# Will this change to a Trainium2 kernel pass its check?

The kernel runs 3 model parts in a row (mamba780, stable3, mt5d) on the 8 cores of one Trainium2 chip. It is written with Tile and Bass and kept as a source tree under src/, which a build step joins into one file. The check builds it, runs it in the instruction-level simulator with the race detector on, and compares the outputs with a reference. The source before the change passes.

## The change

~~~diff
--- a/src/common/clock.py
+++ b/src/common/clock.py
@@ -1,10 +1,11 @@
 from src.common.arena import BF16
 COLUMNS = 256
-def warm(g, bank, count):
+def warm(g, bank, count, behind=None):
     k, out = g.consts, g.arena.bank(bank)[:, :COLUMNS]
-    for _ in range(count):
+    if behind is not None:
+        g.nc.tensor.matmul(out, k.ident[:], behind[:, 0, :128].unsqueeze(1).to_broadcast([128, 2, 128]), start=True, stop=True)
+    for _ in range(count - 1):
         g.nc.tensor.matmul(out, k.ident[:], k.ones32[:].bitcast(BF16), start=True, stop=True)
-    if count:
-        g.pe.up(g.nc.tensor.matmul(out, k.ident[:], k.ones32[:].bitcast(BF16), start=True, stop=True))
-        g.finished(k.ident, k.ones32, g.arena.pairs[bank // 2])
+    g.pe.up(g.nc.tensor.matmul(out, k.ident[:], k.ones32[:].bitcast(BF16), start=True, stop=True))
+    g.finished(k.ident, k.ones32, g.arena.pairs[bank // 2], *(() if behind is None else (behind,)))
 
--- a/src/mamba780/norm.py
+++ b/src/mamba780/norm.py
@@ -1,5 +1,6 @@
 from concourse import mybir
 from src.common.arena import BF16
+from src.common.clock import warm
 from src.mamba780 import config as c
 Act, Alu = mybir.ActivationFunctionType, mybir.AluOpType
 def norm(g, p, at):
@@ -16,6 +17,7 @@
             nc.vector.wait_ge(*at.early)
         gain = p.g_a[:, 6 * half:6 * half + 6].unsqueeze(2).to_broadcast([128, 6, 128])
         at.xt = dve.up(nc.vector.tensor_tensor(p.xt[:, 6 * half:6 * half + 6, :], ps[:, :768].rearrange("p (k t) -> p k t", k=6), gain, Alu.mult))
+    warm(g, 5, 6)
     nc.scalar.wait_ge(*at.x)
     squares = act.up(nc.scalar.activation(p.junk[:], p.x[:], Act.Square, accum_out=p.ssq[:]))
     nc.scalar.wait_ge(pool.sem, at.ready["ident"])
--- a/src/schedule.py
+++ b/src/schedule.py
@@ -24,14 +24,14 @@
     with g.section("mamba in"):
         at.x = g.stream.vectors("m_x", nc.scalar, [(m.x, m.x[:], ins["mamba780_x"][:, :])])
         at.early = g.stream.vectors("m_early", nc.scalar, m_load.early(m, ins))
+        at.rows = g.stream.vectors("rows", nc.scalar, g.vectors.loads)
         at.pid = nc.sync.partition_id()
+        at.late = g.stream.vectors("m_late", nc.sync, m_load.late(m, ins, at.pid))
         at.w_pair = g.stream.vectors("m_pair", nc.sync, m_load.pair(m, ins))
         m_load.gate(g, m, ins, at)
-        at.late = g.stream.vectors("m_late", nc.sync, m_load.late(m, ins, at.pid))
-        at.rows = g.stream.vectors("rows", nc.sync, g.vectors.loads)
         m_load.weights(g, m, ins, at, at.pid)
         s_load.cache(g, s.k, ins["stable3_k_past"], range(1))
-        g.stream.vectors("s_vectors", nc.sync, s_load.vectors(s, ins))
+        s_vectors = g.stream.vectors("s_vectors", nc.sync, s_load.vectors(s, ins))
         s_load.cache(g, s.k, ins["stable3_k_past"], range(1, 12))
         s_load.projections(g, s, ins)
         switch(g, LOG_EXP)
@@ -39,9 +39,11 @@
         at.cleared = links.clear(g, m)
         queries.clear(g, s)
         masks.masks(g, s, at)
+        s_norm.constants(g, s, s_vectors)
         conv.diagonals(g, m, at, range(3, 5), at.early, 7)
         m_norm.norm(g, m, at)
         decay.steps(g, m, at)
+        warm(g, 5, 4)
         switch(g, EXP_TANH)
         conv.diagonals(g, m, at, range(0, 3), at.late, 6)
         at.pair = conv.conv(g, m, at, m.w_pair, at.w_pair, (3, 2), (4, 5))
@@ -51,8 +53,11 @@
         links.links(g, m, at)
         conv.skips(g, m, at)
         at.val = conv.conv(g, m, at, m.w_val, at.w_val, (0, 3), (6, 7))
+        warm(g, 5, 5)
         links.weighted(g, m, at)
+        warm(g, 5, 3)
         mix.mix(g, m, at)
+        warm(g, 5, 3)
         mix.parts(g, m, at)
         switch(g, LOG_EXP)
     x.deal(m.every[:].bitcast(INT32), m.mine[:].bitcast(INT32), "R p S c -> S p R c")
@@ -69,7 +74,9 @@
     with g.section("attention"):
         own = s_load.residual(g, s, m.y0, nc.gpsimd.partition_id())
         s_norm.stats(g, s, at, m.y0)
+        warm(g, 2, 14, m.y0)
         s_norm.norm(g, s, at, m.y0)
+        warm(g, 2, 4)
         project.project(g, s, at)
         v_loads = s_load.cache(g, s.v, ins["stable3_v_past"], range(8))
         nc.sync.wait_ge(*own)
@@ -79,12 +86,12 @@
         t_load.heads(g, ins, at.pid, ("w_q", "w_k", "w_v"), (t.wq, t.wk, t.wv))
         s_load.rest_weights(g, s, ins, at.pid)
         values.clear(g, s, at)
-        project.turn(g, s, at, 0)
+        project.turn(g, s, at)
+        project.product(g, s, at)
         queries.queries(g, s, at)
         scores.scores(g, s, at, 0)
         scored = [at.scored]
-        project.turn(g, s, at, 1)
-        project.product(g, s, at)
+        project.spread(g, s, at)
         softmax.new_scores(g, s, at)
         scores.rows(g, s, at, 0, scored[0])
         scores.scores(g, s, at, 1)
--- a/src/stable3/norm.py
+++ b/src/stable3/norm.py
@@ -2,24 +2,31 @@
 from src.common.arena import BF16
 from src.stable3 import config as c
 Act, Alu, Axis = mybir.ActivationFunctionType, mybir.AluOpType, mybir.AxisListType
+def constants(g, p, ticket):
+    nc, pool = g.nc, g.pool
+    nc.gpsimd.wait_ge(*ticket)
+    pool.up(nc.gpsimd.tensor_scalar(p.turn[:, 1, :c.ROT], p.turn[:, 1, :c.ROT], -1.0, None, Alu.mult))
+    pool.up(nc.gpsimd.tensor_copy(p.gain[:], p.gb[:]))
+    g.finished(p.turn, p.gain, p.gb)
 def stats(g, p, at, y0):
     nc, k, act, dve, pool = g.nc, g.consts, g.act, g.dve, g.pool
     x = y0[:].rearrange("p r c -> p (r c)")
-    at.sin = pool.up(nc.gpsimd.tensor_scalar(p.turn[:, 1, :c.ROT], p.turn[:, 1, :c.ROT], -1.0, None, Alu.mult))
-    at.gain = pool.up(nc.gpsimd.tensor_copy(p.gain[:], p.gb[:]))
     sums = at.arrived = dve.up(nc.vector.tensor_reduce(p.sums[:], x.rearrange("p (i c) -> p i c", i=3), Axis.X, Alu.add))
     nc.vector.wait_ge(dve.sem, sums)
     mean = dve.up(nc.vector.scalar_tensor_tensor(p.sums[:], p.sums[:], 1.0, p.weights[:], Alu.mult, Alu.mult, accum_out=p.mean[:]))
-    nc.scalar.wait_ge(dve.sem, mean)
     for i, span in enumerate((slice(0, c.REPEAT), slice(c.REPEAT, c.INNER))):
-        squares = act.up(nc.scalar.activation(p.h[:, span], x[:, span], Act.Square, bias=p.mean[:], accum_out=p.sq[:, i:i + 1]))
+        squares = act.up(nc.scalar.activation(p.h[:, span], x[:, span], Act.Square, accum_out=p.sq[:, i:i + 1]))
+    nc.vector.wait_ge(dve.sem, mean)
+    square = dve.up(nc.vector.tensor_tensor(p.mean2[:], p.mean[:], p.mean[:], Alu.mult))
     nc.vector.wait_ge(act.sem, squares)
     var = dve.up(nc.vector.scalar_tensor_tensor(p.var[:], p.sq[:, 0:1], 2.0, p.sq[:, 1:2], Alu.mult, Alu.add))
+    nc.vector.wait_ge(dve.sem, var)
+    var = dve.up(nc.vector.scalar_tensor_tensor(p.var[:], p.var[:], 1.0 / c.D, p.mean2[:], Alu.mult, Alu.subtract))
     nc.scalar.wait_ge(dve.sem, var)
-    log = act.up(nc.scalar.activation(p.log[:], p.var[:], Act.Ln, scale=1.0 / c.D, bias=k.eps6[:]))
+    log = act.up(nc.scalar.activation(p.log[:], p.var[:], Act.Ln, bias=k.eps6[:]))
     nc.scalar.wait_ge(act.sem, log)
     at.rstd = act.up(nc.scalar.activation(p.rstd[:], p.log[:], Act.Exp, scale=-0.5))
-    g.finished(y0, p.sums, p.weights, p.mean, p.h, p.sq, p.var, p.log, p.rstd, p.turn, p.gain, p.gb, k.eps6)
+    g.finished(y0, p.sums, p.weights, p.mean, p.h, p.sq, p.var, p.mean2, p.log, p.rstd, k.eps6)
 def norm(g, p, at, y0):
     nc, k, pe, act, dve, pool = g.nc, g.consts, g.pe, g.act, g.dve, g.pool
     x = y0[:].rearrange("p r c -> p (r c)")
@@ -27,8 +34,6 @@
     for out, cols in ((slice(0, c.INNER), slice(0, c.INNER)), (slice(c.INNER, c.D), slice(0, c.REPEAT))):
         at.h = dve.up(nc.vector.tensor_scalar(p.h[:, out], x[:, cols], p.mean[:], p.rstd[:], Alu.add, Alu.mult))
     nc.tensor.wait_ge(dve.sem, at.h)
-    nc.vector.wait_ge(pool.sem, at.gain)
-    nc.scalar.wait_ge(pool.sem, at.gain)
     for bank, tiles in ((0, range(0, 6)), (1, range(6, 14)), (5, range(14, c.KT))):
         ps = g.arena.bank(bank, BF16)
         for i, kt in enumerate(tiles):
--- a/src/stable3/plan.py
+++ b/src/stable3/plan.py
@@ -15,9 +15,9 @@
         take(second, "every", [c.HEAD, 32 * c.B + 32], BF16)
         for name, shape, dtype in (
             ("gb", [128, 2, c.KT], BF16), ("gain", [128, 2, c.KT], F32), ("turn", [c.B, 2, 2 * c.ROT], BF16),
-            ("sums", [128, 3], F32), ("weights", [128, 3], F32), ("mean", [128, 1], F32), ("sq", [128, 2], F32), ("var", [128, 1], F32),
+            ("sums", [128, 3], F32), ("weights", [128, 3], F32), ("mean", [128, 1], F32), ("sq", [128, 2], F32), ("var", [128, 1], F32), ("mean2", [128, 1], F32),
             ("log", [128, 1], F32), ("rstd", [128, 1], F32),
-            ("ht", [128, c.KT, c.B], BF16), ("q", [c.B, c.HEADS, 2 * c.PAD + c.HEAD], BF16), ("k_new", [c.B, c.HEADS, c.HEAD], BF16), ("straight", [c.B, 2, c.HEADS, 2 * c.ROT], F32), ("swap", [c.B, 2, c.HEADS, 2, c.ROT], F32),
+            ("ht", [128, c.KT, c.B], BF16), ("q", [c.B, c.HEADS, 2 * c.PAD + c.HEAD], BF16), ("k_new", [c.B, c.HEADS, c.HEAD], BF16), ("straight", [c.B, 2, c.HEADS, 2 * c.ROT], F32), ("swap", [c.B, 2, c.HEADS, 2, c.ROT], F32), ("k_raw", [c.B, c.HEADS, c.HEAD], F32),
             ("v_new", [c.B, c.OWN], BF16), ("s_new", [c.B, c.HEADS], F32),
             ("new", [128, c.THIRDS], F32), ("top", [128, c.THIRDS], F32), ("shift_by", [128, c.THIRDS], F32), ("total", [128, c.THIRDS], F32),
             ("p_new", [128, c.THIRDS], F32), ("inverse", [128, c.THIRDS], F32),
--- a/src/stable3/project.py
+++ b/src/stable3/project.py
@@ -12,33 +12,39 @@
                                     start=kt == 0, stop=kt == c.KT - 1)
     at.qkv = pe.up(last)
     g.finished(p.ht, *p.w, *g.arena.pairs[1:3])
-def turn(g, p, at, i):
+def turn(g, p, at):
     nc, pe, act, dve = g.nc, g.pe, g.act, g.dve
-    ps = g.arena.bank(2 + i)[:c.B, :c.OWN].rearrange("p (h e) -> p h e", h=c.HEADS)
-    out = p.k_new[:] if i else p.q[:, :, c.PAD:c.PAD + c.HEAD]
+    nc.scalar.wait_ge(pe.sem, at.qkv)
+    at.k_raw = act.up(nc.scalar.copy(p.k_raw[:].rearrange("p h e -> p (h e)"), g.arena.bank(3)[:c.B, :c.OWN]))
+    act.up(nc.scalar.copy(p.v_new[:], g.arena.bank(4)[:c.B, :c.OWN]))
     nc.vector.wait_ge(pe.sem, at.qkv)
-    nc.vector.wait_ge(g.pool.sem, at.sin)
+    at.turned = rotate(g, p, nc.vector, dve, g.arena.bank(2)[:c.B, :c.OWN].rearrange("p (h e) -> p h e", h=c.HEADS), p.q[:, :, c.PAD:c.PAD + c.HEAD], 0)
+    g.finished(p.q, p.k_raw, p.v_new, p.turn, p.straight, p.swap, *g.arena.pairs[1:3])
+def rotate(g, p, engine, count, source, out, i):
     shape = [c.B, c.HEADS, 2 * c.ROT]
-    dve.up(nc.vector.tensor_tensor(p.straight[:, i], ps[:, :, :2 * c.ROT], p.turn[:, 0, :].unsqueeze(1).to_broadcast(shape), Alu.mult))
+    count.up(engine.tensor_tensor(p.straight[:, i], source[:, :, :2 * c.ROT], p.turn[:, 0, :].unsqueeze(1).to_broadcast(shape), Alu.mult))
     for s in range(2):
         sin = p.turn[:, 1, c.ROT * s:c.ROT * (s + 1)].unsqueeze(1).to_broadcast([c.B, c.HEADS, c.ROT])
-        crossed = dve.up(nc.vector.tensor_tensor(p.swap[:, i, :, s, :], ps[:, :, c.ROT * (1 - s):c.ROT * (2 - s)], sin, Alu.mult))
-    plain = dve.up(nc.vector.tensor_copy(out[:, :, 2 * c.ROT:], ps[:, :, 2 * c.ROT:]))
-    nc.vector.wait_ge(dve.sem, crossed)
-    at.turned = dve.up(nc.vector.tensor_tensor(out[:, :, :2 * c.ROT], p.straight[:, i], p.swap[:, i].rearrange("p h s r -> p h (s r)"), Alu.add))
-    g.finished(p.k_new if i else p.q, p.turn, p.straight, p.swap, g.arena.pairs[1])
+        crossed = count.up(engine.tensor_tensor(p.swap[:, i, :, s, :], source[:, :, c.ROT * (1 - s):c.ROT * (2 - s)], sin, Alu.mult))
+    count.up(engine.tensor_copy(out[:, :, 2 * c.ROT:], source[:, :, 2 * c.ROT:]))
+    engine.wait_ge(count.sem, crossed)
+    return count.up(engine.tensor_tensor(out[:, :, :2 * c.ROT], p.straight[:, i], p.swap[:, i].rearrange("p h s r -> p h (s r)"), Alu.add))
 def product(g, p, at):
-    nc, pe, act, dve = g.nc, g.pe, g.act, g.dve
-    nc.scalar.wait_ge(pe.sem, at.qkv)
-    act.up(nc.scalar.copy(p.v_new[:], g.arena.bank(4)[:c.B, :c.OWN]))
-    nc.vector.wait_ge(dve.sem, at.turned)
-    both = dve.up(nc.vector.tensor_tensor(p.product[:], p.q[:, :, c.PAD:c.PAD + c.HEAD], p.k_new[:], Alu.mult))
-    nc.vector.wait_ge(dve.sem, both)
+    nc, act, dve, pool = g.nc, g.act, g.dve, g.pool
+    nc.gpsimd.wait_ge(act.sem, at.k_raw)
+    turned = rotate(g, p, nc.gpsimd, pool, p.k_raw[:], p.k_new[:], 1)
+    nc.gpsimd.wait_ge(pool.sem, turned)
+    nc.gpsimd.wait_ge(dve.sem, at.turned)
+    at.product = pool.up(nc.gpsimd.tensor_tensor(p.product[:], p.q[:, :, c.PAD:c.PAD + c.HEAD], p.k_new[:], Alu.mult))
+    g.finished(p.q, p.k_raw, p.k_new, p.turn, p.straight, p.swap, p.product)
+def spread(g, p, at):
+    nc, dve = g.nc, g.dve
+    nc.vector.wait_ge(g.pool.sem, at.product)
     summed = dve.up(nc.vector.tensor_reduce(p.s_new[:], p.product[:], Axis.X, Alu.add))
     nc.vector.wait_ge(dve.sem, summed)
     shape = [c.B, 2, 16, 2]
     new = p.s_new[:].rearrange("p (a l) -> p a l", a=2).unsqueeze(2).to_broadcast(shape)
     for q in range(2):
         at.s_spread = dve.up(nc.vector.tensor_tensor(p.s_spread[:, q], p.by_seq[:, q].unsqueeze(1).unsqueeze(3).to_broadcast(shape), new, Alu.mult))
-    g.finished(p.v_new, p.q, p.k_new, p.product, p.s_new, p.s_spread, p.by_seq, g.arena.pairs[2])
+    g.finished(p.product, p.s_new, p.s_spread, p.by_seq)
 
--- a/src/stable3/scores.py
+++ b/src/stable3/scores.py
@@ -5,7 +5,7 @@
     for ready in at.qb.values():
         nc.tensor.wait_ge(*ready)
     if n == 1:
-        nc.tensor.wait_ge(dve.sem, at.turned)
+        nc.tensor.wait_ge(g.act.sem, at.k_raw)
     elif n == 2:
         nc.tensor.wait_ge(dve.sem, at.st[0])
     for i in range(c.IN_THIRD):
~~~

## Review

The diff adds warm calls reading consts ident and ones32 on the tensor engine, moves loads between queues, and drops the mean wait ahead of Square. Question, from the diff: where are warm, ident, ones32, y0 and the arrival counts named over src/?

~~~text
$ grep -rnE 'warm\(|ones32|ident\b|ready\[|y0|at\.early|at\.late|at\.rows' src
src/main.py:29:        inboxes = [m.every, m.y0, s.every, t.x, t.rests, t.every1, t.every2, t.every3, t.last]
src/stable3/norm.py:5:def stats(g, p, at, y0):
src/stable3/norm.py:7:    x = y0[:].rearrange("p r c -> p (r c)")
src/stable3/norm.py:22:    g.finished(y0, p.sums, p.weights, p.mean, p.h, p.sq, p.var, p.log, p.rstd, p.turn, p.gain, p.gb, k.eps6)
src/stable3/norm.py:23:def norm(g, p, at, y0):
src/stable3/norm.py:25:    x = y0[:].rearrange("p r c -> p (r c)")
src/stable3/norm.py:35:            turned = nc.tensor.transpose(ps[:, 128 * i:128 * i + 128], p.h[:, kt::c.KT], k.ident[:])
src/stable3/norm.py:44:    g.finished(y0, p.mean, p.h, p.rstd, p.gain, p.ht, k.ident, g.arena.pairs[0], g.arena.pairs[2])
src/stable3/queries.py:20:                last = nc.tensor.transpose(ps[:, first:first + c.B], p.q[:, h, c.PAD + d:c.PAD + d + 128], k.ident[:c.B, :c.B])
src/stable3/queries.py:25:    g.finished(p.q, p.qb, k.ident, g.arena.pairs[0], g.arena.pairs[2])
src/stable3/masks.py:6:    ident = k.ident32[:]
src/stable3/masks.py:7:    nc.vector.wait_ge(pool.sem, at.ready["ident32"])
src/stable3/masks.py:9:        dve.up(nc.vector.tensor_reduce(out, ident[:c.B, :c.B].rearrange(pattern, n=c.THIRDS, q=2), axis, Alu.add))
src/stable3/masks.py:12:        dve.up(nc.vector.tensor_reduce(one, ident.rearrange("p (q a i l) -> p q i a l", q=2, a=2, l=2)[:, a], Axis.XY, Alu.add))
src/stable3/masks.py:14:        dve.up(nc.vector.tensor_reduce(one, ident.rearrange("p (q a i l) -> p a l q i", q=2, a=2, l=2)[:, a], Axis.XY, Alu.add))
src/stable3/masks.py:15:    side = dve.up(nc.vector.tensor_reduce(p.by_side[:], ident.rearrange("p (x l) -> p l x", l=2), Axis.X, Alu.add))
src/stable3/load.py:30:def residual(g, p, y0, pid):
src/stable3/load.py:31:    flat = y0[32:].rearrange("p r c -> p (r c)")
src/stable3/load.py:36:    ], y0)
src/stable3/keys.py:21:                last = nc.tensor.transpose(ps[:, 128 * i:128 * i + 128], flat[:, 128 * i:128 * i + 128], g.consts.ident[:])
src/stable3/keys.py:24:                warm(g, warm_bank, 2)
src/stable3/keys.py:29:        g.finished(g.consts.ident, g.arena.pairs[3], *self.p.k[start:-(-self.count // c.TURNS)])
src/mamba780/norm.py:7:    nc.tensor.wait_ge(pool.sem, at.ready["ident"])
src/mamba780/norm.py:12:            turned = nc.tensor.transpose(ps[:, 128 * i:128 * i + 128], p.x[:, 6 * half + i::c.KT], k.ident[:])
src/mamba780/norm.py:16:            nc.vector.wait_ge(*at.early)
src/mamba780/norm.py:21:    nc.scalar.wait_ge(pool.sem, at.ready["ident"])
src/mamba780/norm.py:26:    nc.vector.wait_ge(pool.sem, at.ready["after32"])
src/mamba780/norm.py:31:    done = pe.up(nc.tensor.matmul(ps, k.ones32[:], p.rdiag[:], start=True, stop=True))
src/mamba780/norm.py:34:    g.finished(p.x, p.xt, p.g_a, p.junk, p.ssq, p.log, p.rstd, p.rdiag, p.rb, k.ident, k.ident32, k.ones32, k.eps5, *g.arena.pairs[:2])
src/mamba780/links.py:27:        last = nc.tensor.transpose(ps[:, 128 * m:128 * m + 128], p.ut[:, m, :], k.ident[:])
src/mamba780/links.py:35:    g.finished(p.ut, p.vd, p.dt, k.ident, g.arena.pairs[1])
src/mamba780/plan.py:35:        take(inbox, "y0", [128, 8, c.OUT], BF16)
src/mamba780/conv.py:8:    nc.tensor.wait_ge(g.pool.sem, at.ready["ident"])
src/mamba780/conv.py:11:        last = nc.tensor.transpose(tp[:, c.TAPS * m:c.TAPS * m + c.TAPS], p.taps[:, 128 * m:128 * m + 128], k.ident[:c.TAPS, :c.TAPS])
src/mamba780/conv.py:21:                at.diag[m] = dve.sem, dve.up(nc.vector.tensor_scalar(out, k.ident[:], tap, None, Alu.mult))
src/mamba780/conv.py:23:                at.diag[m] = act.sem, act.up(nc.scalar.activation(out, k.ident[:], Act.Copy, scale=tap))
src/mamba780/conv.py:24:    g.finished(p.taps, p.taps_t, p.tap_diag, k.ident, g.arena.pairs[bank // 2])
src/mamba780/conv.py:27:    nc.vector.wait_ge(*at.late)
src/mamba780/conv.py:30:        at.skip = dve.up(nc.vector.tensor_scalar(p.skip_diag[half, h // 2, :], k.ident[half, :], p.skip[half, h:h + 1], None, Alu.mult))
src/mamba780/conv.py:31:    g.finished(p.skip, p.skip_diag, k.ident)
(82 lines in all)
~~~

In the 40 lines shown of 82, src/mamba780/norm.py line 7 holds the tensor engine for ready ident, and ones32 appears at line 31 after a separate after32 wait by the vector engine at line 26. Question: in what order does the constants code, which warm reads as g.consts, write ident and ones32, and by which engine?

~~~text
$ cat -n src/common/consts.py | sed -n '1,50p'
1	from concourse import mybir
2	from src.common.arena import BF16, F32
3	Alu = mybir.AluOpType
4	class Consts:
5	    def __init__(self, region):
6	        self.tensors = []
7	        def take(name, shape, dtype):
8	            return region.take(name, shape, dtype, self.tensors)
9	        self.ident = take("ident", [128, 128], BF16)
10	        self.ident32 = take("ident32", [128, 128], F32)
11	        self.ones32 = take("ones32", [128, 128], F32)
12	        self.upto32 = take("upto32", [128, 128], F32)
13	        self.after32 = take("after32", [128, 128], F32)
14	        self.eps5 = take("eps5", [128, 1], F32)
15	        self.eps6 = take("eps6", [128, 1], F32)
16	        self.ones = take("ones", [128, 1], BF16)
17	def build(program):
18	    nc, k, pool, ready = program.nc, program.consts, program.pool, {}
19	    for tensor, value in ((k.eps5, 1e-5), (k.eps6, 1e-6), (k.ones, 1.0)):
20	        pool.up(nc.gpsimd.memset(tensor[:], value))
21	    for name, sign, compare in (("ident", 1, Alu.is_equal), ("ident32", 1, Alu.is_equal), ("ones32", 0, None),
22	                                ("upto32", 1, Alu.is_ge), ("after32", -1, Alu.is_gt)):
23	        out = getattr(k, name)[:]
24	        filled = ready[name] = pool.up(nc.gpsimd.memset(out, 1.0))
25	        if compare:
26	            nc.gpsimd.wait_ge(pool.sem, filled)
27	            ready[name] = pool.up(nc.gpsimd.affine_select(out, out, [[sign, 128]], compare, 0.0, base=0, channel_multiplier=-sign))
28	    program.finished(*k.tensors)
29	    return ready
~~~

The first listing showed that src/mamba780/norm.py holds both the ident and the after32 waits around the new warm call of the diff. Question: in that file, which waits stand on the tensor engine ahead of the inserted warm, and which banks does norm itself use there?

~~~text
$ cat -n src/mamba780/norm.py | sed -n '1,36p'
1	from concourse import mybir
2	from src.common.arena import BF16
3	from src.mamba780 import config as c
4	Act, Alu = mybir.ActivationFunctionType, mybir.AluOpType
5	def norm(g, p, at):
6	    nc, k, pe, act, dve, pool = g.nc, g.consts, g.pe, g.act, g.dve, g.pool
7	    nc.tensor.wait_ge(pool.sem, at.ready["ident"])
8	    nc.tensor.wait_ge(*at.x)
9	    for half in range(2):
10	        ps = g.arena.bank(half, BF16)
11	        for i in range(6):
12	            turned = nc.tensor.transpose(ps[:, 128 * i:128 * i + 128], p.x[:, 6 * half + i::c.KT], k.ident[:])
13	        done = pe.up(turned)
14	        nc.vector.wait_ge(pe.sem, done)
15	        if half == 0:
16	            nc.vector.wait_ge(*at.early)
17	        gain = p.g_a[:, 6 * half:6 * half + 6].unsqueeze(2).to_broadcast([128, 6, 128])
18	        at.xt = dve.up(nc.vector.tensor_tensor(p.xt[:, 6 * half:6 * half + 6, :], ps[:, :768].rearrange("p (k t) -> p k t", k=6), gain, Alu.mult))
19	    nc.scalar.wait_ge(*at.x)
20	    squares = act.up(nc.scalar.activation(p.junk[:], p.x[:], Act.Square, accum_out=p.ssq[:]))
21	    nc.scalar.wait_ge(pool.sem, at.ready["ident"])
22	    nc.scalar.wait_ge(act.sem, squares)
23	    log = act.up(nc.scalar.activation(p.log[:], p.ssq[:], Act.Ln, scale=1.0 / c.D, bias=k.eps5[:]))
24	    nc.scalar.wait_ge(act.sem, log)
25	    at.rstd = act.up(nc.scalar.activation(p.rstd[:], p.log[:], Act.Exp, scale=-0.5))
26	    nc.vector.wait_ge(pool.sem, at.ready["after32"])
27	    nc.vector.wait_ge(act.sem, at.rstd)
28	    diag = dve.up(nc.vector.tensor_scalar(p.rdiag[:], k.ident32[:], p.rstd[:], None, Alu.mult))
29	    nc.tensor.wait_ge(dve.sem, diag)
30	    ps = g.arena.bank(2)[:, :128]
31	    done = pe.up(nc.tensor.matmul(ps, k.ones32[:], p.rdiag[:], start=True, stop=True))
32	    nc.vector.wait_ge(pe.sem, done)
33	    at.rb = dve.up(nc.vector.tensor_copy(p.rb[:], ps))
34	    g.finished(p.x, p.xt, p.g_a, p.junk, p.ssq, p.log, p.rstd, p.rdiag, p.rb, k.ident, k.ident32, k.ones32, k.eps5, *g.arena.pairs[:2])
~~~

The norm file and constants answered: within norm itself, the tensor waits ahead of the new warm are those for ident and x (lines 7-8 of src/mamba780/norm.py, banks 0 and 1), while src/common/consts.py fills ones32 after ident and ident32 on gpsimd (lines 21-27). Open: ones32 read early, Square without the mean wait, bank overlap, reordered loads, the reordered turn. Question, from the schedule hunks: what runs ahead of m_norm.norm, and where are constants built?

~~~text
$ cat -n src/schedule.py | sed -n '1,78p'
1	from types import SimpleNamespace
2	from concourse import mybir
3	import concourse.bass as bass
4	from src.common import consts
5	from src.common.clock import warm
6	from src.common.tables import EXP_TANH, LOG_EXP, switch
7	from src.mamba780 import conv, decay, finish, gate, links, mix
8	from src.mamba780 import load as m_load
9	from src.mamba780 import norm as m_norm
10	from src.mt5d import add_out, cross_attention, forward, own_attention, prepare, source
11	from src.mt5d import load as t_load
12	from src.mt5d import norm as t_norm
13	from src.stable3 import config as sc
14	from src.stable3 import keys, masks, out, project, queries, scores, softmax, values
15	from src.stable3 import load as s_load
16	from src.stable3 import norm as s_norm
17	Engine = mybir.EngineType
18	ORDERED = {Engine.PE, Engine.Activation, Engine.DVE, Engine.Pool}
19	INT32 = mybir.dt.int32
20	def by_core(columns):
21	    return columns.rearrange("t (r c) -> t r c", r=8)
22	def mamba(g, m, s, t, at, x, ins, outs, turns):
23	    nc = g.nc
24	    with g.section("mamba in"):
25	        at.x = g.stream.vectors("m_x", nc.scalar, [(m.x, m.x[:], ins["mamba780_x"][:, :])])
26	        at.early = g.stream.vectors("m_early", nc.scalar, m_load.early(m, ins))
27	        at.pid = nc.sync.partition_id()
28	        at.w_pair = g.stream.vectors("m_pair", nc.sync, m_load.pair(m, ins))
29	        m_load.gate(g, m, ins, at)
30	        at.late = g.stream.vectors("m_late", nc.sync, m_load.late(m, ins, at.pid))
31	        at.rows = g.stream.vectors("rows", nc.sync, g.vectors.loads)
32	        m_load.weights(g, m, ins, at, at.pid)
33	        s_load.cache(g, s.k, ins["stable3_k_past"], range(1))
34	        g.stream.vectors("s_vectors", nc.sync, s_load.vectors(s, ins))
35	        s_load.cache(g, s.k, ins["stable3_k_past"], range(1, 12))
36	        s_load.projections(g, s, ins)
37	        switch(g, LOG_EXP)
38	        at.ready = consts.build(g)
39	        at.cleared = links.clear(g, m)
40	        queries.clear(g, s)
41	        masks.masks(g, s, at)
42	        conv.diagonals(g, m, at, range(3, 5), at.early, 7)
43	        m_norm.norm(g, m, at)
44	        decay.steps(g, m, at)
45	        switch(g, EXP_TANH)
46	        conv.diagonals(g, m, at, range(0, 3), at.late, 6)
47	        at.pair = conv.conv(g, m, at, m.w_pair, at.w_pair, (3, 2), (4, 5))
48	        decay.fade(g, m, at)
49	        at.vectors = g.vectors.turn(g, at.rows, 7)
50	        gate.gate(g, m, at)
51	        links.links(g, m, at)
52	        conv.skips(g, m, at)
53	        at.val = conv.conv(g, m, at, m.w_val, at.w_val, (0, 3), (6, 7))
54	        links.weighted(g, m, at)
55	        mix.mix(g, m, at)
56	        mix.parts(g, m, at)
57	        switch(g, LOG_EXP)
58	    x.deal(m.every[:].bitcast(INT32), m.mine[:].bitcast(INT32), "R p S c -> S p R c")
59	    with g.section("turn a"):
60	        turns.turn("ADADADADADADADAD")
61	    with g.section("mamba out"):
62	        finish.finish(g, m, at)
63	    x.gather(m.y0[:], m.y[:], "R p c -> S p R c")
64	    nc.gpsimd.dma_start(out=by_core(outs[0][:, :]), in_=m.y0[:])
65	    with g.section("turn b"):
66	        turns.turn("ADADADADADADAD")
67	def stable(g, m, s, t, at, x, ins, outs, turns):
68	    nc = g.nc
69	    with g.section("attention"):
70	        own = s_load.residual(g, s, m.y0, nc.gpsimd.partition_id())
71	        s_norm.stats(g, s, at, m.y0)
72	        s_norm.norm(g, s, at, m.y0)
73	        project.project(g, s, at)
74	        v_loads = s_load.cache(g, s.v, ins["stable3_v_past"], range(8))
75	        nc.sync.wait_ge(*own)
76	        nc.sync.wait_ge(g.pe.sem, at.h_read)
77	        v_loads += s_load.cache(g, s.v, ins["stable3_v_past"], range(8, 12))
78	        s_load.head_weights(g, s, ins, at.pid)
~~~

The schedule shows consts.build at line 38 and conv.diagonals with bank argument 7 at line 42, ahead of m_norm.norm at line 43; masks at line 41 stand between. Question, from line 42 and from the hunk that adds warm ahead of the later diagonals: which waits does src/mamba780/conv.py give the tensor engine, and could one of them reach past the fill of ones32?

~~~text
$ cat -n src/mamba780/conv.py | sed -n '1,62p'
1	from concourse import mybir
2	from src.common.arena import BF16
3	from src.mamba780 import config as c
4	Act, Alu = mybir.ActivationFunctionType, mybir.AluOpType
5	def diagonals(g, p, at, tiles, ticket, bank):
6	    nc, k, pe, act, dve = g.nc, g.consts, g.pe, g.act, g.dve
7	    tp = g.arena.bank(bank, BF16)
8	    nc.tensor.wait_ge(g.pool.sem, at.ready["ident"])
9	    nc.tensor.wait_ge(*ticket)
10	    for m in tiles:
11	        last = nc.tensor.transpose(tp[:, c.TAPS * m:c.TAPS * m + c.TAPS], p.taps[:, 128 * m:128 * m + 128], k.ident[:c.TAPS, :c.TAPS])
12	    done = pe.up(last)
13	    span = slice(c.TAPS * tiles.start, c.TAPS * tiles.stop)
14	    nc.vector.wait_ge(pe.sem, done)
15	    taps = dve.up(nc.vector.tensor_scalar(p.taps_t[:, span], tp[:, span], 0.5, None, Alu.mult))
16	    (nc.vector if tiles.start else nc.scalar).wait_ge(dve.sem, taps)
17	    for m in tiles:
18	        for j in range(c.TAPS):
19	            tap, out = p.taps_t[:, c.TAPS * m + j:c.TAPS * m + j + 1], p.tap_diag[:, m, j, :]
20	            if tiles.start:
21	                at.diag[m] = dve.sem, dve.up(nc.vector.tensor_scalar(out, k.ident[:], tap, None, Alu.mult))
22	            else:
23	                at.diag[m] = act.sem, act.up(nc.scalar.activation(out, k.ident[:], Act.Copy, scale=tap))
24	    g.finished(p.taps, p.taps_t, p.tap_diag, k.ident, g.arena.pairs[bank // 2])
25	def skips(g, p, at):
26	    nc, k, dve = g.nc, g.consts, g.dve
27	    nc.vector.wait_ge(*at.late)
28	    for h in range(c.HEADS):
29	        half = slice(64 * (h % 2), 64 * (h % 2) + 64)
30	        at.skip = dve.up(nc.vector.tensor_scalar(p.skip_diag[half, h // 2, :], k.ident[half, :], p.skip[half, h:h + 1], None, Alu.mult))
31	    g.finished(p.skip, p.skip_diag, k.ident)
32	def conv(g, p, at, weights, ready, tiles, banks):
33	    nc, pe, act, dve = g.nc, g.pe, g.act, g.dve
34	    first, n = tiles
35	    span = slice(first, first + n)
36	    ps = g.arena.bank(banks[0])[:, :128 * n].rearrange("p (m t) -> p m t", m=n)
37	    nc.tensor.wait_ge(*ready)
38	    for m in range(n):
39	        for kt in range(c.KT):
40	            last = nc.tensor.matmul(ps[:, m, :], weights[:, kt, 128 * m:128 * m + 128], p.xt[:, kt, :], start=kt == 0, stop=kt == c.KT - 1)
41	    done = pe.up(last)
42	    nc.vector.wait_ge(pe.sem, done)
43	    nc.vector.wait_ge(dve.sem, at.rb)
44	    wide = dve.up(nc.vector.tensor_tensor(p.wide[:, span, 3:], ps, p.rb[:].unsqueeze(1).to_broadcast([128, n, 128]), Alu.mult))
45	    nc.tensor.wait_ge(dve.sem, wide)
46	    nc.tensor.wait_ge(*at.diag[first + n - 1])
47	    nc.tensor.wait_ge(g.pool.sem, at.cleared)
48	    ps = g.arena.bank(banks[1])[:, :128 * n].rearrange("p (m t) -> p m t", m=n)
49	    for m in range(first, first + n):
50	        for j in range(c.TAPS):
51	            last = nc.tensor.matmul(ps[:, m - first, :], p.tap_diag[:, m, j, :], p.wide[:, m, j:j + 128], start=j == 0, stop=j == c.TAPS - 1)
52	    done = pe.up(last)
53	    nc.scalar.wait_ge(pe.sem, done)
54	    tanh = act.up(nc.scalar.activation(p.tanh[:, span, :], ps, Act.Tanh))
55	    nc.vector.wait_ge(act.sem, tanh)
56	    ready = dve.up(nc.vector.scalar_tensor_tensor(p.ut[:, span, :], p.tanh[:, span, :], 1.0, ps, Alu.add, Alu.mult))
57	    g.finished(p.ut, p.tanh, p.wide, p.tap_diag, p.rb, p.xt, weights, g.arena.pairs[banks[0] // 2], g.arena.pairs[banks[1] // 2])
58	    return ready
~~~

Lines 8-9 of src/mamba780/conv.py add only waits for ident and the early ticket on the tensor engine, so those lines do not close the ones32 read. Question, from g.finished, g.pe, g.pool, g.section and g.arena in the diff: where are they defined?

~~~text
$ grep -rnE 'def |TileContext|class |race|sync|semaphore|add_dep|ORDERED' src/common
src/common/clock.py:3:def warm(g, bank, count):
src/common/section.py:1:class Count:
src/common/section.py:2:    def __init__(self, tc, name):
src/common/section.py:3:        self.sem, self.n = tc.alloc_semaphore(name), 0
src/common/section.py:4:    def up(self, instruction):
src/common/section.py:8:class Program:
src/common/section.py:9:    def __init__(self, tc, arena, consts, vectors, stream):
src/common/section.py:13:    def section(self, name):
src/common/section.py:15:    def finished(self, *tensors):
src/common/section.py:19:class Section:
src/common/section.py:20:    def __init__(self, program, name):
src/common/section.py:23:    def __enter__(self):
src/common/section.py:31:    def __exit__(self, *error):
src/common/arena.py:5:class Region:
src/common/arena.py:6:    def __init__(self, arena, start, end):
src/common/arena.py:8:    def again(self, skip=0):
src/common/arena.py:10:    def take(self, name, shape, dtype, owner=None):
src/common/arena.py:21:class Arena:
src/common/arena.py:22:    def __init__(self, nc, stack):
src/common/arena.py:29:    def bank(self, i, dtype=F32):
src/common/stream.py:2:class Stream:
src/common/stream.py:3:    def __init__(self, tc):
src/common/stream.py:5:        self.ring = [tc.alloc_semaphore(f"load{i}") for i in range(DEPTH)]
src/common/stream.py:8:    def enter(self, done):
src/common/stream.py:10:    def load(self, tensor, out, source):
src/common/stream.py:14:            self.nc.sync.wait_ge(sem, self.counts[slot])
src/common/stream.py:17:            self.nc.sync.wait_ge(self.ring[before], self.counts[before])
src/common/stream.py:18:        self.nc.sync.dma_start(out=out, in_=source).then_inc(sem, 16)
src/common/stream.py:23:    def vectors(self, name, engine, loads, *sources):
src/common/stream.py:24:        sem, count = self.tc.alloc_semaphore(name), 16 * len(loads)
src/common/tables.py:2:def switch(g, name):
src/common/consts.py:4:class Consts:
src/common/consts.py:5:    def __init__(self, region):
src/common/consts.py:7:        def take(name, shape, dtype):
src/common/consts.py:17:def build(program):
src/common/vectors.py:3:class Vectors:
src/common/vectors.py:4:    def __init__(self, region):
src/common/vectors.py:8:    def add(self, source):
src/common/vectors.py:14:    def turn(self, g, ticket, bank):
src/common/exchange.py:2:class Exchange:
(44 lines in all)
~~~

The listing put Count, Program.finished and Section in src/common/section.py, and the ring and ticket code in src/common/stream.py, without showing whether Tile orders accesses itself. Question, from g.finished and g.section: do lines of src/common/section.py turn instructions of one section into a unit?

~~~text
$ cat -n src/common/section.py | sed -n '1,50p'
1	class Count:
2	    def __init__(self, tc, name):
3	        self.sem, self.n = tc.alloc_semaphore(name), 0
4	    def up(self, instruction):
5	        instruction.then_inc(self.sem, 1)
6	        self.n += 1
7	        return self.n
8	class Program:
9	    def __init__(self, tc, arena, consts, vectors, stream):
10	        self.tc, self.nc, self.arena, self.consts, self.vectors, self.stream = tc, tc.nc, arena, consts, vectors, stream
11	        self.pe, self.act, self.dve, self.pool = (Count(tc, n) for n in ("pe", "act", "dve", "pool"))
12	        self.open = None
13	    def section(self, name):
14	        return Section(self, name)
15	    def finished(self, *tensors):
16	        for count in (self.pe, self.act, self.dve, self.pool):
17	            if count.n:
18	                self.open.done.setdefault((count.sem, count.n), []).extend(t[:] for t in tensors)
19	class Section:
20	    def __init__(self, program, name):
21	        self.program, self.done = program, {}
22	        self.guard = program.tc.tile_critical(name=name, done=self.done)
23	    def __enter__(self):
24	        p = self.program
25	        for count in (p.pe, p.act, p.dve, p.pool):
26	            count.n = 0
27	        p.open = self
28	        p.stream.enter(self.done)
29	        self.guard.__enter__()
30	        return self
31	    def __exit__(self, *error):
32	        self.program.open = None
33	        return self.guard.__exit__(*error)
~~~

Section wraps its body in tc.tile_critical (line 22 of src/common/section.py), restarts the four counts and hands a done dict to it; those lines do not say whether waits are added inside. Question, from that call: how does the library describe tile_critical?

~~~text
$ grep -rnE 'tile_critical|race_detect|RaceDetect|race detector|vector clock|happens.before' lib/concourse
(library or docs, not printed)
~~~

The listing pointed to line 849 of lib/concourse/tile_rust.pyi for the definition of tile_critical, without giving the rule on waits. Question, from the tile_critical definition it pointed to at line 849: does Tile add waits between instructions inside a critical body, or leave their order to the written ones?

~~~text
$ cat -n lib/concourse/tile_rust.pyi | sed -n '845,915p'
(library or docs, not printed)
~~~

The stub lines 849-855 of lib/concourse/tile_rust.pyi give the signature with its done argument and no rule about waits inside the body, so that question stands. Question, from the same call: do the pages of docs state who orders instructions inside tile_critical, and what the simulator's detector counts as an order?

~~~text
$ grep -rnE 'tile_critical|critical (body|section)|race detector|happens.before' docs
(library or docs, not printed)
~~~

Line 118 of docs/trainium-docs/programming-models/02-tile.md answered: between the instructions of one critical body Tile inserts no wait, so the order of the ones32 fill and the new warm in the same body rests on written waits. What the detector counts was not shown. Question, from the x and early tickets that the tensor engine awaits: does vectors in src/common/stream.py make those loads wait for gpsimd, which could order the fill indirectly?

~~~text
$ cat -n src/common/stream.py | sed -n '1,40p'
1	DEPTH = 8
2	class Stream:
3	    def __init__(self, tc):
4	        self.tc, self.nc = tc, tc.nc
5	        self.ring = [tc.alloc_semaphore(f"load{i}") for i in range(DEPTH)]
6	        self.counts, self.issued, self.done = [0] * DEPTH, 0, None
7	        self.flight = DEPTH
8	    def enter(self, done):
9	        self.counts, self.done = [0] * DEPTH, done
10	    def load(self, tensor, out, source):
11	        slot = self.issued % DEPTH
12	        sem = self.ring[slot]
13	        if self.counts[slot]:
14	            self.nc.sync.wait_ge(sem, self.counts[slot])
15	        before = (self.issued - self.flight) % DEPTH
16	        if self.flight < DEPTH and self.counts[before]:
17	            self.nc.sync.wait_ge(self.ring[before], self.counts[before])
18	        self.nc.sync.dma_start(out=out, in_=source).then_inc(sem, 16)
19	        self.issued += 1
20	        self.counts[slot] += 16
21	        self.done[(sem, self.counts[slot])] = [tensor[:]]
22	        return sem, self.counts[slot]
23	    def vectors(self, name, engine, loads, *sources):
24	        sem, count = self.tc.alloc_semaphore(name), 16 * len(loads)
25	        for _, out, source in loads:
26	            engine.dma_start(out=out, in_=source).then_inc(sem, 16)
27	        self.done[(sem, count)] = [t[:] for t in {id(t): t for t in [*sources, *(t for t, _, _ in loads)]}.values()]
28	        return sem, count
~~~

Lines 23-28 of src/common/stream.py show that a vectors ticket has its own semaphore raised by its DMAs, with no gpsimd wait ahead, so the x and early tickets carry no order after the ones32 fill. Question, from the inserted warm: does any other tensor-engine wait or barrier in src/ (clear, masks, switch included) stand ahead of it in the mamba in section?

~~~text
$ grep -rnE 'tensor\.wait_ge|barrier|drain|engines?\[|wait_ge\(.*(after32|ones32|cleared)' src
src/stable3/norm.py:29:    nc.tensor.wait_ge(dve.sem, at.h)
src/stable3/queries.py:11:    nc.tensor.wait_ge(dve.sem, at.turned)
src/stable3/queries.py:16:            nc.tensor.wait_ge(*free[bank])
src/stable3/values.py:16:    nc.tensor.wait_ge(dve.sem, spread)
src/stable3/values.py:26:    nc.tensor.wait_ge(dve.sem, at.pb[n])
src/stable3/values.py:30:            nc.tensor.wait_ge(*tickets[pair // c.IN_LOAD])
src/stable3/values.py:42:    nc.tensor.wait_ge(dve.sem, at.new_diag)
src/stable3/project.py:6:    nc.tensor.wait_ge(dve.sem, at.ht_dve)
src/stable3/project.py:7:    nc.tensor.wait_ge(act.sem, at.ht_act)
src/stable3/scores.py:6:        nc.tensor.wait_ge(*ready)
src/stable3/scores.py:8:        nc.tensor.wait_ge(dve.sem, at.turned)
src/stable3/scores.py:10:        nc.tensor.wait_ge(dve.sem, at.st[0])
src/stable3/softmax.py:8:    nc.tensor.wait_ge(dve.sem, at.s_spread)
src/stable3/keys.py:19:                nc.tensor.wait_ge(*self.free[side])
src/mamba780/mix.py:8:    nc.tensor.wait_ge(dve.sem, at.skip)
src/mamba780/mix.py:9:    nc.tensor.wait_ge(dve.sem, at.vd)
src/mamba780/mix.py:24:    nc.tensor.wait_ge(*at.w_o)
src/mamba780/mix.py:25:    nc.tensor.wait_ge(dve.sem, at.mg)
src/mamba780/mix.py:35:    nc.tensor.wait_ge(act.sem, at.m2)
src/mamba780/norm.py:7:    nc.tensor.wait_ge(pool.sem, at.ready["ident"])
src/mamba780/norm.py:8:    nc.tensor.wait_ge(*at.x)
src/mamba780/norm.py:26:    nc.vector.wait_ge(pool.sem, at.ready["after32"])
src/mamba780/norm.py:29:    nc.tensor.wait_ge(dve.sem, diag)
src/mamba780/decay.py:7:    nc.tensor.wait_ge(dve.sem, at.xt)
src/mamba780/decay.py:30:    nc.tensor.wait_ge(dve.sem, at.adt_up)
src/mamba780/links.py:14:    nc.tensor.wait_ge(dve.sem, at.pair)
src/mamba780/links.py:25:    nc.tensor.wait_ge(dve.sem, at.val)
src/mamba780/links.py:30:    nc.vector.wait_ge(pool.sem, at.cleared)
src/mamba780/gate.py:8:    nc.tensor.wait_ge(*at.w_z)
src/mamba780/conv.py:8:    nc.tensor.wait_ge(g.pool.sem, at.ready["ident"])
src/mamba780/conv.py:9:    nc.tensor.wait_ge(*ticket)
src/mamba780/conv.py:37:    nc.tensor.wait_ge(*ready)
src/mamba780/conv.py:45:    nc.tensor.wait_ge(dve.sem, wide)
src/mamba780/conv.py:46:    nc.tensor.wait_ge(*at.diag[first + n - 1])
src/mamba780/conv.py:47:    nc.tensor.wait_ge(g.pool.sem, at.cleared)
src/common/vectors.py:17:        nc.tensor.wait_ge(*ticket)
src/mt5d/norm.py:18:            nc.tensor.wait_ge(*halves[half])
src/mt5d/norm.py:33:    nc.tensor.wait_ge(dve.sem, at.diag)
src/mt5d/norm.py:41:        nc.tensor.wait_ge(*ticket)
src/mt5d/norm.py:42:    nc.tensor.wait_ge(dve.sem, at.xt)
(52 lines in all)
~~~

The printed list, cut at 40 of 52 lines, shows ident at line 7 and x at line 8 of src/mamba780/norm.py as tensor waits ahead of the inserted warm, and no ident32, ones32 or after32 wait for that engine in the printed part. Question: does the check report the ones32 read of that warm as an unordered access?

## Verdict

1. The change inserts warm(g, 5, 6) in src/mamba780/norm.py after the transposes of lines 9-18. warm issues tensor matmuls that read ident and ones32.
2. src/common/consts.py lines 21-27 fill, on gpsimd, ident, then ident32, then ones32. ready["ident"] is the count of the ident select, so it is reached before the ones32 memset.
3. Before the change, the ones32 matmul at norm.py line 31 stood behind the tensor wait on diag (line 29); the vector engine made diag after waiting for after32 (line 26), which follows ones32.
4. The new warm stands ahead of that. Its tensor waits are ident (conv.py line 8, norm.py line 7), the early ticket (conv.py line 9) and x (norm.py line 8). src/common/stream.py lines 23-28 give those tickets DMA semaphores with no gpsimd wait.
5. The bodies are critical sections (section.py line 22), and between the instructions of one body Tile inserts no wait, as the documentation page says. Nothing read orders the ones32 memset before the matmul. This weighs most and likely comes out as a race.
6. Open, not closed by lines read: Square in stats without its mean wait on y0; warm on banks 2 and 5 against earlier readers; the y0 read by warm; the reordered loads; the gpsimd turn and the bank 2 and 3 waits in scores; the variance from mean2.

Forecast: data race.

## The check

~~~text
tile_stack_mamba780_stable3_mt5d.py: 43 modules, 1541 lines
E   concourse.bass_interp.WorkerRaceCondition: Worker process crashed during simulation: 1 (exit code 1), 2 (exit code 1), 3 (exit code 1), 4 (exit code 1), 5 (exit code 1), 6 (exit code 1), 7 (exit code 1)
E   Worker 1 raised bass_rust.RaceCondition: Single-core race (core 0)
E   READ(timed_kernel/ones32_96) without proper synchronization with prior op WRITE(timed_kernel/ones32_96) which is Pool instruction #13, but this READ is only synchronized with Pool instructions through #10.
E   Prior Instruction I-367 :  PL Memset out=[dt.float32@timed_kernel/ones32_96_set:[[128, 128], [1, 128]]] mode=Const constant=1065353216  update:S[pool]++1 layer=timed_kernel
E   Current Instruction I-424 :  PE Matmult out=[dt.float32@pair2_set+512:[[1024, 128], [1, 256]]] in=[dt.bfloat16@timed_kernel/ones32_96_set:[[256, 128], [1, 256]], dt.bfloat16@timed_kernel/ident_94_set:[[128, 128], [1, 128]]] start_tensor_calc=True stop_tensor_calc=True tile_size=(128, 128) tile_position=(0, 0)  layer=timed_kernel
E   Prior WRITE AP: PhysicalAccessPattern(ap=[[128, 128], [1, 128]], offset=0, dtype=dt.float32, dynamic_ap_info=None, memref='timed_kernel/ones32_96', memsetref='timed_kernel/ones32_96_set', shape_register=None, bass_ap=None)
E   Current READ AP: PhysicalAccessPattern(ap=[[256, 128], [1, 256]], offset=0, dtype=dt.bfloat16, dynamic_ap_info=None, memref='timed_kernel/ones32_96', memsetref='timed_kernel/ones32_96_set', shape_register=None, bass_ap=None)
E   Shadow view of prior WRITE:31
E   Shadow view of current READ:81
E   Prior Instruction Traceback:
E     File "test_sim_stack_mamba780_stable3_mt5d.py", line 1161, in test_tile_stack_mamba780_stable3_mt5d
E       _rtest()
E     File "test_sim_stack_mamba780_stable3_mt5d.py", line 867, in test_tile_stack_mamba780_stable3_mt5d
E       _ret = tile_stack_mamba780_stable3_mt5d_kernel(tc, ins, outs)
E     File "src/main.py:33, in tile_stack_mamba780_stable3_mt5d_kernel
E       schedule__run(g, m, s, t, common_exchange__Exchange(cc), ins, outs)
E     File "src/schedule.py:185, in schedule__run
E       schedule__mamba(g, m, s, t, at, x, ins, outs, turns)
E     File "src/schedule.py:38, in schedule__mamba
E       at.ready = common_consts__build(g)
E     File "src/common/consts.py:24, in common_consts__build
E       filled = ready[name] = pool.up(nc.gpsimd.memset(out, 1.0))
E   Current Instruction Traceback:
E     File "test_sim_stack_mamba780_stable3_mt5d.py", line 1161, in test_tile_stack_mamba780_stable3_mt5d
E       _rtest()
E     File "test_sim_stack_mamba780_stable3_mt5d.py", line 867, in test_tile_stack_mamba780_stable3_mt5d
E       _ret = tile_stack_mamba780_stable3_mt5d_kernel(tc, ins, outs)
E     File "src/main.py:33, in tile_stack_mamba780_stable3_mt5d_kernel
E       schedule__run(g, m, s, t, common_exchange__Exchange(cc), ins, outs)
E     File "src/schedule.py:185, in schedule__run
E       schedule__mamba(g, m, s, t, at, x, ins, outs, turns)
E     File "src/schedule.py:44, in schedule__mamba
E       mamba780_norm__norm(g, m, at)
E     File "src/mamba780/norm.py:20, in mamba780_norm__norm
E       common_clock__warm(g, 5, 6)
E     File "src/common/clock.py:8, in common_clock__warm
E       g.nc.tensor.matmul(out, k.ident[:], k.ones32[:].bitcast(common_arena__BF16), start=True, stop=True)
E   caused by RuntimeError: in instruction I-424: OpDebugInfo(OpDebugInfoData { op_name: None, tensorizer_id: None, filename: Some("tile_stack_mamba780_stable3_mt5d.py"), lineno: Some(280), bass_funcname: Some("common_clock__warm"), kernel_name: Some("test_tile_stack_mamba780_stable3_mt5d:timed_kernel"), 
E   (The other workers' errors are in this exception's `raised`, and on stderr.)
1 failed
~~~

## Finding the cause

The check answered yes: RaceCondition on ones32, memset at src/common/consts.py line 24 against the matmul of warm from src/mamba780/norm.py line 20, with the tensor engine ordered only through Pool instruction 10 while the memset is 13. Question: does a tensor wait for ready ones32 directly ahead of that warm remove this report, and does any other report follow?

The message names a tensor Matmult read of ones32 that is not ordered after the Pool memset of it: the memset is Pool instruction #13, and the reader is synchronized through #10 alone. The reader is warm(g, 5, 6), which the change added at src/mamba780/norm.py line 20. src/common/consts.py lines 21-27 fill ident, ident32 and ones32 in that order, and ready["ident"] is the count reached by the ident select. Ahead of the warm, the tensor engine waits for ready["ident"], the early ticket and x, none of which follows the ones32 memset. The older ones32 matmul in norm stood behind diag, for which the vector engine had waited for after32. A tensor wait for ready["ones32"] ahead of the added warm gives the missing order.

~~~diff
--- a/src/mamba780/norm.py
+++ b/src/mamba780/norm.py
@@ -17,6 +17,7 @@
             nc.vector.wait_ge(*at.early)
         gain = p.g_a[:, 6 * half:6 * half + 6].unsqueeze(2).to_broadcast([128, 6, 128])
         at.xt = dve.up(nc.vector.tensor_tensor(p.xt[:, 6 * half:6 * half + 6, :], ps[:, :768].rearrange("p (k t) -> p k t", k=6), gain, Alu.mult))
+    nc.tensor.wait_ge(pool.sem, at.ready["ones32"])
     warm(g, 5, 6)
     nc.scalar.wait_ge(*at.x)
     squares = act.up(nc.scalar.activation(p.junk[:], p.x[:], Act.Square, accum_out=p.ssq[:]))
~~~

The ones32 report likely disappears, since the tensor engine then follows the memset, and gpsimd fills the constants without waiting for the tensor engine. The check likely passes; the Square read of y0 and the PSUM banks of the other warm calls remain unread risks that could still raise a report.

~~~text
tile_stack_mamba780_stable3_mt5d.py: 43 modules, 1542 lines
Relative error of output 0 in the simulator: 3.768e-03
Relative error of output 1 in the simulator: 4.823e-03
Relative error of output 2 in the simulator: 7.770e-03
1 passed
~~~

## Why

The change put warm(g, 5, 6) into src/mamba780/norm.py, and its matmuls read ones32 on the tensor engine. In src/common/consts.py gpsimd fills ident, then ident32, then ones32. The tensor wait for at.ready["ident"] can be met before the ones32 memset, and the early and x tickets count DMAs instead. The run of the changed kernel raised RaceCondition: the Matmult read ones32 while synchronized with Pool through #10, and the memset is Pool instruction #13. With one tensor wait for at.ready["ones32"] added directly ahead of that warm, and nothing else altered, the check passed, which isolates this cause.

In norm, a tensor read of ones32 failed with no Pool count later than ident's ordered ahead of it, and held behind the ones32 count or behind diag, which the vector engine computes after waiting for after32.

Read before the verdict: src/common/consts.py:1-50, src/mamba780/norm.py:1-36, src/schedule.py:1-78, src/mamba780/conv.py:1-62, src/common/section.py:1-50, lib/concourse/tile_rust.pyi:845-915, src/common/stream.py:1-40.
